# Will this change to a Trainium2 kernel pass its check?

The kernel runs 3 model parts in a row (wavlm, owsm, tinymoe) on the 8 cores of one Trainium2 chip. It is written with Tile and Bass and kept as a source tree under src/, which a build step joins into one file. The check builds it, runs it in the instruction-level simulator with the race detector on, and compares the outputs with a reference. The source before the change passes.

## The change

~~~diff
--- a/src/owsm/load.py
+++ b/src/owsm/load.py
@@ -4,36 +4,33 @@
 from src.common.toeplitz import base_rows, spread_rows
 from src.owsm.config import HALF, KT, MLP, WIDE
 from src.owsm.plan import DOWN, MERGE, UP, WO, WOUT
-def load_packs(cx, t):
-    ins, q = cx.ins, cx.nc.gpsimd
-    pid = q.partition_id()
+def load_vectors(cx, t):
+    ins, nc = cx.ins, cx.nc
     for key in ("g_a", "b_a", "g_g", "b_g", "b_q", "b_k", "b_v", "g_s", "b_s", "g_m", "b_m"):
         t.vec.add(key, ins["owsm_" + key][:])
     for half in range(2):
-        at = q.snap(pid * 256 + half * MLP)
+        at = nc.sync.snap(cx.pid * 256 + half * MLP)
         t.vec.add(f"b_in{half}", ins["owsm_b_in"][bass.ds(at, 256)])
     t.tapvec.add("taps", ins["owsm_taps"][:, :].rearrange("j f -> (j f)"))
     merge = ins["owsm_merge_taps"]
     for j in range(3):
         for branch in range(2):
-            at = q.snap(pid % 2 * (HALF * P) + branch * KT * P)
+            at = nc.sync.snap(cx.pid % 2 * (HALF * P) + branch * KT * P)
             t.tapvec.add(f"merge{j}{branch}", merge[j, bass.ds(at, HALF * P)])
-    for out, in_ in t.vec.loads + t.tapvec.loads:
-        q.dma_start(out=out, in_=in_)
-def load_rows(cx, t):
-    ins, nc = cx.ins, cx.nc
-    tiles, loads = [], []
+    tiles = [t.vec.tiles.rows, t.tapvec.tiles.rows]
+    loads = t.vec.loads + t.tapvec.loads
     for name, key in (("mb_rows", "b_merge"), ("bo_rows", "b_o"), ("bout_rows", "b_out"), ("bup_rows", "b_mup"), ("bdown_rows", "b_mdown")):
-        tiles.append(getattr(t, name))
-        loads.append((tiles[-1][:], ins["owsm_" + key][:].rearrange("(r c) -> r c", c=P)))
+        tile = getattr(t, name)
+        tiles.append(tile)
+        loads.append((tile[:], ins["owsm_" + key][:].rearrange("(r c) -> r c", c=P)))
     table = np.ones((CORES, 2, WIDE), np.float32)
     for core in range(CORES):
         for u, owner in enumerate((core, core ^ 1)):
             table[core, u, 0] = owner > 0
             table[core, u, -1] = owner < CORES - 1
     table = nc.inline_tensor(table.reshape(CORES, 2 * WIDE), name="owsm_edges")
+    tiles.append(t.mask)
     mask = t.mask[:].rearrange("p u n -> p (u n)")
-    tiles.append(t.mask)
     loads.append((mask, table[bass.ds(cx.pid, 1), :].to_broadcast([HALF, 2 * WIDE])))
     cx.stream.load([x[:] for x in tiles], loads)
 def load_bias(cx, t):
@@ -60,12 +57,14 @@
     load_bias(cx, t)
 def load_wo(cx, t):
     cx.stream.rows(t, WO, cx.ins["owsm_w_o"][:, :])
-def load_wout(cx, t):
-    cx.stream.rows(t, WOUT, cx.ins["owsm_w_out"][:, :])
+def load_wout(cx, t, half):
+    rows = KT * P
+    cx.stream.rows(t, WOUT[2 * half : 2 * half + 2], cx.ins["owsm_w_out"][rows * half : rows * (half + 1), :])
 def load_merge(cx, t, branch):
     at = cx.nc.sync.snap(cx.pid % 2 * (HALF * P) + branch * KT * P)
     cx.stream.rows(t, [MERGE[branch]], cx.ins["owsm_w_merge"][bass.ds(at, HALF * P), :])
-def load_ffn(cx, t):
+def load_up(cx, t):
     cx.stream.rows(t, UP, cx.ins["owsm_w_mup"][:, :])
+def load_down(cx, t):
     cx.stream.rows(t, DOWN, cx.ins["owsm_w_mdown"][:, :])
 
--- a/src/schedule.py
+++ b/src/schedule.py
@@ -61,12 +61,12 @@
     use(cx, "exp")
     w_load.spread_bias(cx, w)
     w_load.load_own(cx, w)
-    o_load.load_packs(cx, o)
     w_load.load_weights(cx, w)
-    w_load.load_rows(cx, w)
     o_load.load_first(cx, o)
     o_load.load_qkv(cx, o)
-    o_load.load_rows(cx, o)
+    w_load.load_down(cx, w, 0, 1)
+    w_load.load_rows(cx, w)
+    o_load.load_vectors(cx, o)
     t_load.load_vectors(cx, t)
     o_prep.clear(cx, o)
     w_load.turn_tokens(cx, w)
@@ -81,7 +81,7 @@
     w_load.turn_own(cx, w)
     warm(cx, 7, 10)
     cx.stream.after(w_attend.take_mix(cx, w))
-    w_load.load_down(cx, w, 0, 2)
+    w_load.load_down(cx, w, 1, 3)
     one, zero = w_out.out_proj(cx, w, 1, 3, 4, 6), w_out.out_proj(cx, w, 0, 1, 2)
     step(one, 3)
     warm(cx, 6, 1)
@@ -109,8 +109,8 @@
     ups = f1.ups(1)
     step(ups)
     cx.stream.after(cx.last_mm)
-    w_load.load_down(cx, w, 2, 3)
     o_load.load_wo(cx, o)
+    o_load.load_wout(cx, o, 0)
     finish(ups)
     f1.activate(1)
     use(cx, "exp")
@@ -125,7 +125,7 @@
     last = w_ffn.last_norm(cx, w, 1, f1, 0)
     step(last)
     cx.stream.after(cx.last_mm)
-    o_load.load_wout(cx, o)
+    o_load.load_wout(cx, o, 1)
     weave(last, *hidden)
     weave(o_hand.take_over(cx, o, w.y0T[:, :, W_OWN + PART :], 0), *hidden)
     finish(*hidden)
@@ -138,23 +138,22 @@
     finish(o_prep.fold_inputs(cx, o, 4), o_prep.fold_qkv(cx, o, 5))
     finish(f0.downs(1))
     f0.give_sums()
-    finish(f0.downs(0))
-    f0.park(w.parked)
-    warm(cx, 2, 2)
     inputs = o_cgmlp.inputs(cx, o, (6, 7, 0, 1))
     step(inputs)
     cx.stream.after(cx.last_mm)
     finish(inputs)
     o_load.load_merge(cx, o, 0)
     o_load.load_merge(cx, o, 1)
-    o_load.load_ffn(cx, o)
+    o_load.load_up(cx, o)
     use(cx, "exp")
     o_attend.queries_keys(cx, o, (2, 3))
     outputs = [w_finish.turn_back(cx, w, 1, 0)]
     weave(o_cgmlp.local_stats(cx, o, 4), o_attend.values(cx, o, (5, 6)))
     finish(*outputs)
     attention, norm = o_attend.attend(cx, o, 5), o_cgmlp.norm_values(cx, o, (6, 7))
-    finish(attention)
+    weave(attention, f0.downs(0))
+    f0.park(w.parked)
+    o_load.load_down(cx, o)
     o_win.send_mix(cx, o)
     step(norm)
     warm(cx, 0, 9)
@@ -177,11 +176,11 @@
     merge = o_merge.merge(cx, o, own, (4, 5))
     step(merge)
     keys = t_load.turn_keys(cx, t, (0, 1))
-    step(keys, 4)
+    step(keys, 3)
     finish(w_finish.turn_back(cx, w, 0, 7), merge)
     cx.stream.after(cx.last_mm)
     t_load.load_past(cx, t, "vals")
-    finish(o_mlp.norm(cx, o, 4))
+    weave(o_mlp.norm(cx, o, 4), keys)
     use(cx, "silu")
     f = o_mlp.make_ffn(cx, o, ((2,), (3,)), (6, 7))
     f.give_tokens()
~~~

## Review

The diff reorders loads in src/schedule.py, splits load_wout and load_ffn in src/owsm/load.py, and moves f0.downs(0) with f0.park. What order of loads and matmuls does src/schedule.py have around the first changed lines?

~~~text
$ cat -n src/schedule.py | sed -n '50,128p'
50	    y0 = [dram(f"y0_block{b}", [CORES - 1, W_OWN, W_D], BF) for b in range(2)]
51	    w.__dict__["y0_all"] = [y[:, :, :] for y in y0]
52	    o.__dict__["y1_all"] = dram("y1_rows", [CORES - 1, O_OWN, O_D], BF)[:, :, :]
53	    cx.nc.gpsimd.memset(t.parts[:], 0.0)
54	    tiles = [w.got, w.peer0, w.peer1, w.back0, w.back1, o.xh, o.stats, o.mixes, o.gateds, o.back, o.hpeer, o.fback, t.hroot, t.parts]
55	    cx.exchange = Exchange(cx, [x[:] for x in tiles] + w.y0_all + [o.y1_all], TRANSFERS)
56	def wavlm(cx, w, o, t):
57	    warm(cx, 7, 15)
58	    w_load.clear(cx, w)
59	    w_load.load_inputs(cx, w)
60	    w_load.load_vectors(cx, w)
61	    use(cx, "exp")
62	    w_load.spread_bias(cx, w)
63	    w_load.load_own(cx, w)
64	    o_load.load_packs(cx, o)
65	    w_load.load_weights(cx, w)
66	    w_load.load_rows(cx, w)
67	    o_load.load_first(cx, o)
68	    o_load.load_qkv(cx, o)
69	    o_load.load_rows(cx, o)
70	    t_load.load_vectors(cx, t)
71	    o_prep.clear(cx, o)
72	    w_load.turn_tokens(cx, w)
73	    w.pack.turn(7)
74	    w_qkv.two_heads(cx, w)
75	    w_qkv.third_head(cx, w)
76	    attention = w_attend.attend(cx, w)
77	    step(attention)
78	    w_qkv.values(cx, w)
79	    finish(attention)
80	    w_attend.send_mix(cx, w)
81	    w_load.turn_own(cx, w)
82	    warm(cx, 7, 10)
83	    cx.stream.after(w_attend.take_mix(cx, w))
84	    w_load.load_down(cx, w, 0, 2)
85	    one, zero = w_out.out_proj(cx, w, 1, 3, 4, 6), w_out.out_proj(cx, w, 0, 1, 2)
86	    step(one, 3)
87	    warm(cx, 6, 1)
88	    step(one)
89	    step(zero)
90	    step(one)
91	    step(zero)
92	    for bank, pack in zip((5, 6, 7), (o.vec, o.tapvec, t.vec)):
93	        pack.turn(bank)
94	    warm(cx, 2, 2)
95	    finish(one)
96	    f1 = w_ffn.make_ffn(cx, w, 1, ((0, 5), (6, 7)), (4, 3))
97	    f1.give_tokens()
98	    prepared = o_prep.prepare(cx, o)
99	    step(prepared, 8)
100	    finish(f1.ups(0))
101	    for n in (2, 3, 3):
102	        step(zero)
103	        warm(cx, 6, n)
104	    finish(zero)
105	    use(cx, "gelu")
106	    f1.activate(0)
107	    f0 = w_ffn.make_ffn(cx, w, 0, ((1, 2), (6, 7)), (7, 3))
108	    f0.give_tokens()
109	    ups = f1.ups(1)
110	    step(ups)
111	    cx.stream.after(cx.last_mm)
112	    w_load.load_down(cx, w, 2, 3)
113	    o_load.load_wo(cx, o)
114	    finish(ups)
115	    f1.activate(1)
116	    use(cx, "exp")
117	    hidden = [f0.ups(0), f0.ups(1)]
118	    step(hidden[0])
119	    finish(f1.downs(1))
120	    f1.give_sums()
121	    finish(prepared, t_load.tables(cx, t))
122	    o_load.spread_bias(cx, o)
123	    finish(f1.downs(0))
124	    step(hidden[0])
125	    last = w_ffn.last_norm(cx, w, 1, f1, 0)
126	    step(last)
127	    cx.stream.after(cx.last_mm)
128	    o_load.load_wout(cx, o)
~~~

Lines 50-128 show the load order and that f0 uses banks ((1,2),(6,7)) and (7,3), with the first hunks at 64-69, 84, 112. What do lines 128-206 run between the old place of f0.downs(0) and the new one, and which banks do those calls name?

~~~text
$ cat -n src/schedule.py | sed -n '128,206p'
128	    o_load.load_wout(cx, o)
129	    weave(last, *hidden)
130	    weave(o_hand.take_over(cx, o, w.y0T[:, :, W_OWN + PART :], 0), *hidden)
131	    finish(*hidden)
132	    return f0
133	def owsm(cx, w, o, t, f0):
134	    own = w.y0T[:, :, W_OWN + PART :]
135	    use(cx, "gelu")
136	    f0.activate(0)
137	    f0.activate(1)
138	    finish(o_prep.fold_inputs(cx, o, 4), o_prep.fold_qkv(cx, o, 5))
139	    finish(f0.downs(1))
140	    f0.give_sums()
141	    finish(f0.downs(0))
142	    f0.park(w.parked)
143	    warm(cx, 2, 2)
144	    inputs = o_cgmlp.inputs(cx, o, (6, 7, 0, 1))
145	    step(inputs)
146	    cx.stream.after(cx.last_mm)
147	    finish(inputs)
148	    o_load.load_merge(cx, o, 0)
149	    o_load.load_merge(cx, o, 1)
150	    o_load.load_ffn(cx, o)
151	    use(cx, "exp")
152	    o_attend.queries_keys(cx, o, (2, 3))
153	    outputs = [w_finish.turn_back(cx, w, 1, 0)]
154	    weave(o_cgmlp.local_stats(cx, o, 4), o_attend.values(cx, o, (5, 6)))
155	    finish(*outputs)
156	    attention, norm = o_attend.attend(cx, o, 5), o_cgmlp.norm_values(cx, o, (6, 7))
157	    finish(attention)
158	    o_win.send_mix(cx, o)
159	    step(norm)
160	    warm(cx, 0, 9)
161	    finish(norm)
162	    gate = o_cgmlp.gate(cx, o, (6, 7))
163	    for f in range(2):
164	        step(gate)
165	        o_win.send_gated(cx, o, f)
166	    finish(o_merge.attention_branch(cx, o, 0))
167	    last = w_ffn.last_norm(cx, w, 0, f0, 6)
168	    step(last)
169	    o_merge.smooth(cx, o, 0, 1)
170	    gated = o_merge.gated_branch(cx, o, 2)
171	    step(gated)
172	    cx.stream.after(cx.last_mm)
173	    t_load.load_past(cx, t, "keys")
174	    step(last)
175	    finish(gated, last)
176	    o_merge.smooth(cx, o, 1, 3)
177	    merge = o_merge.merge(cx, o, own, (4, 5))
178	    step(merge)
179	    keys = t_load.turn_keys(cx, t, (0, 1))
180	    step(keys, 4)
181	    finish(w_finish.turn_back(cx, w, 0, 7), merge)
182	    cx.stream.after(cx.last_mm)
183	    t_load.load_past(cx, t, "vals")
184	    finish(o_mlp.norm(cx, o, 4))
185	    use(cx, "silu")
186	    f = o_mlp.make_ffn(cx, o, ((2,), (3,)), (6, 7))
187	    f.give_tokens()
188	    finish(f.ups(0))
189	    f.activate(0)
190	    ups = f.ups(1)
191	    step(ups)
192	    cx.stream.after(cx.last_mm)
193	    t_load.load_weights(cx, t)
194	    finish(ups)
195	    f.activate(1)
196	    finish(f.downs(1))
197	    f.give_sums()
198	    use(cx, "exp")
199	    finish(f.downs(0), keys)
200	    cx.nc.scalar.copy(o.y1T[:], f.finish())
201	def tinymoe(cx, w, o, t):
202	    t_qkv.norm_input(cx, t, o.y1T[:, :, 0:SEQ])
203	    o_mlp.turn_back(cx, o, 6)
204	    finish(t_load.fold(cx, t))
205	    warm(cx, 7, 10)
206	    t_qkv.project_new(cx, t)
~~~

The diff loads WOUT in two halves, the first of them earlier, loads UP and DOWN apart with DOWN later, and moves w_load.load_down and f0.park. Which lines define WOUT, UP, DOWN, WO, MERGE, parked, stream.after and stream.rows?

~~~text
$ grep -rnE 'WOUT|\bUP\b|\bDOWN\b|\bWO\b|MERGE\b|parked|def after|def rows|def load\b|def load_down|def park|def downs' src
src/wavlm/plan.py:6:UP = [f"up{i}" for i in range(KT // 2)]
src/wavlm/plan.py:7:DOWN = [f"down{i}" for i in range(HT // 4)]
src/wavlm/plan.py:48:    t.put(book, **{name: ([P, 2, HID // 2], BF) for name in UP})
src/wavlm/plan.py:49:    t.put(book, **{name: ([P, 4, D], BF) for name in DOWN})
src/wavlm/plan.py:65:    t.put(book, parked=([P, KT, OWN], F32))
src/wavlm/ffn.py:5:from src.wavlm.plan import DOWN, UP
src/wavlm/ffn.py:17:        up=[getattr(t, UP[k // 2])[:, k % 2, :] for k in range(KT)],
src/wavlm/ffn.py:18:        down=[getattr(t, DOWN[k // 4])[:, k % 4, :] for k in range(HT)],
src/wavlm/ffn.py:28:    if f.parked is None:
src/wavlm/ffn.py:31:        f.finish_parked(post[:])
src/wavlm/load.py:6:from src.wavlm.plan import DOWN, UP
src/wavlm/load.py:56:    s.rows(t, UP, ins["wavlm_w_up"][:, :])
src/wavlm/load.py:57:def load_down(cx, t, first, end):
src/wavlm/load.py:59:    cx.stream.rows(t, DOWN[first:end], rows)
src/schedule.py:142:    f0.park(w.parked)
src/common/pair_ffn.py:24:    parked: Any = None
src/common/pair_ffn.py:45:    def downs(self, side, each=24):
src/common/pair_ffn.py:58:    def park(self, tile):
src/common/pair_ffn.py:60:        self.parked = tile
src/common/pair_ffn.py:61:    def finish_parked(self, out):
src/common/pair_ffn.py:62:        self.cx.nc.vector.tensor_tensor(out, self.parked[:], self.back[:], ALU.add)
src/common/stream.py:8:    def after(self, instruction):
src/common/stream.py:10:    def load(self, tiles, pairs, queue=None):
src/common/stream.py:23:    def rows(self, plan, names, matrix, cut=1):
src/owsm/mlp.py:7:from src.owsm.plan import DOWN, UP
src/owsm/mlp.py:18:        up=tiles_of(t, UP, KT // 2),
src/owsm/mlp.py:19:        down=tiles_of(t, DOWN, KT // 2),
src/owsm/merge.py:4:from src.owsm.plan import MERGE, WO, WOUT
src/owsm/merge.py:13:    return branch(cx, t, bank, t.bo_rows, tiles_of(t, WO, KT // 2), [t.mixes[:, r] for r in range(KT)], 0)
src/owsm/merge.py:16:    weights = tiles_of(t, WOUT, KT // 2)
src/owsm/merge.py:26:    weights = tiles_of(t, MERGE, HALF)
src/owsm/plan.py:6:WO = ["wo0", "wo1"]
src/owsm/plan.py:7:WOUT = ["wout0", "wout1", "wout2", "wout3"]
src/owsm/plan.py:8:MERGE = ["merge0", "merge1"]
src/owsm/plan.py:9:UP = ["up0", "up1"]
src/owsm/plan.py:10:DOWN = ["down0", "down1"]
src/owsm/plan.py:37:    t.put(book, **{n: ([P, KT // 2, D // 2], BF) for n in WO + WOUT})
src/owsm/plan.py:38:    t.put(book, **{n: ([P, HALF, D], BF) for n in MERGE})
src/owsm/plan.py:40:    t.put(book, **{n: ([P, KT // 2, HID // 2], BF) for n in UP})
src/owsm/plan.py:41:    t.put(book, **{n: ([P, KT // 2, D], BF) for n in DOWN})
(47 lines in all)
~~~

The grep placed OWSM weights at src/owsm/plan.py:37-41 through t.put(book, ...). First hazard: weights loaded earlier (wout0, wout1, up) may lie on bytes of WavLM weights still read by the later f0.downs(0). Which book and which preceding allocations set their addresses?

~~~text
$ cat -n src/owsm/plan.py | sed -n '1,78p'
1	from src.common.arena import Book, Plan
2	from src.common.hw import BF, CORES, F32, P
3	from src.common.norm import NormTiles
4	from src.common.pack import Pack
5	from src.owsm.config import D, HALF, HEADS, HID, KT, MERGE_TAPS, OWN, PAD, QT, SEEN, SPAN, TAPS, TOK, WIDE
6	WO = ["wo0", "wo1"]
7	WOUT = ["wout0", "wout1", "wout2", "wout3"]
8	MERGE = ["merge0", "merge1"]
9	UP = ["up0", "up1"]
10	DOWN = ["down0", "down1"]
11	def make_plan(cx, swap_start, attn_start, work_start):
12	    t = Plan(cx.arena, "o_")
13	    keep = t.__dict__.__setitem__
14	    book = Book("mid")
15	    t.put(
16	        book,
17	        wqkv=([P, KT, 3 * P], BF),
18	        win=([P, KT, 4 * P], BF),
19	        toep=([P, HEADS, SPAN], BF),
20	        xmine=([P, SEEN, OWN], BF),
21	        q0=([P, TOK], BF),
22	        q1=([P, TOK], BF),
23	        k=([P, TOK], BF),
24	        vT=([P, TOK], BF),
25	        v=([P, QT, P], BF),
26	        gate=([P, 2, TOK + 2], BF),
27	        val=([P, 2, TOK], BF),
28	        dev=([P, 2, TOK], BF),
29	        root=([P, TOK], F32),
30	        norm=([P, 2, TOK + 2 * PAD], BF),
31	        diag=([P, 2, TAPS, P], BF),
32	        parts=([P, 3, TOK + 2], BF),
33	    )
34	    t.put(book, **{f"prob{i}": ([P, TOK], BF) for i in range(3)})
35	    t.put(book, **{f"probT{i}": ([P, QT, P], BF) for i in range(3)})
36	    book = Book("attn", attn_start)
37	    t.put(book, **{n: ([P, KT // 2, D // 2], BF) for n in WO + WOUT})
38	    t.put(book, **{n: ([P, HALF, D], BF) for n in MERGE})
39	    book = Book("ffn")
40	    t.put(book, **{n: ([P, KT // 2, HID // 2], BF) for n in UP})
41	    t.put(book, **{n: ([P, KT // 2, D], BF) for n in DOWN})
42	    book = Book("own")
43	    t.put(
44	        book,
45	        mdiag=([P, 2 * HALF, MERGE_TAPS, P], BF),
46	        part=([P, KT, OWN], BF),
47	        x2=([P, KT, OWN], BF),
48	        h=([P, KT, OWN], BF),
49	        hid=([P, KT, 2, OWN], BF),
50	        fpart=([P, KT, OWN], BF),
51	        y1T=([P, KT, OWN], BF),
52	    )
53	    keep("norm_x", NormTiles(t, book, "nx", KT, OWN))
54	    t.put(book, y1=([OWN, D], BF))
55	    t.put(Book("own", 2 * HALF * MERGE_TAPS * P * 2), stat=([1, 2, TOK], F32), toep32=([32, HEADS, SPAN + 96], BF))
56	    book = Book("work", work_start)
57	    t.put(
58	        book,
59	        sendm=([P, CORES, 2, WIDE], BF),
60	        sendg=([P, CORES, 2, 2, WIDE], BF),
61	        pair=([P, 2 * HALF, 2, WIDE], BF),
62	        m=([P, 2 * HALF, 2, OWN], BF),
63	    )
64	    book = Book("swap", swap_start)
65	    t.put(
66	        book,
67	        xh=([P, CORES, SEEN, OWN], BF),
68	        stats=([CORES, 2, TOK], F32),
69	        mixes=([P, CORES, 2, WIDE], BF),
70	        gateds=([P, CORES, 2, 2, WIDE], BF),
71	        back=([P, KT, OWN], BF),
72	        hpeer=([P, KT, OWN], BF),
73	        fback=([P, KT, OWN], BF),
74	    )
75	    keep("swap_end", book.at)
76	    book = cx.const_book
77	    t.put(
78	        book,
~~~

The same grep placed WavLM up0.., down0.. at src/wavlm/plan.py:48-49 and parked at line 65. For the overlap hazard, at what offsets of the book do these lie, and what else does that plan put on the same bytes?

~~~text
$ cat -n src/wavlm/plan.py | sed -n '1,78p'
1	from src.common.arena import Book, Plan
2	from src.common.hw import BF, F32, P
3	from src.common.norm import NormTiles
4	from src.common.pack import Pack
5	from src.wavlm.config import BLOCK, D, HEADS, HID, HT, KT, OWN, PART, QT, SPAN, TAIL, W
6	UP = [f"up{i}" for i in range(KT // 2)]
7	DOWN = [f"down{i}" for i in range(HT // 4)]
8	def make_plan(cx):
9	    t = Plan(cx.arena, "w_")
10	    book = Book("attn")
11	    t.put(
12	        book,
13	        wo2=([P, 4, D], BF),
14	        wo1=([P, 2, D], BF),
15	        own=([P, D], BF),
16	        ownT=([P, KT, 2 * OWN], BF),
17	        mixT2=([P, QT, P], BF),
18	        mixT1=([P, QT, 2, 2, PART], BF),
19	    )
20	    keep(t, "after_out", book.at)
21	    t.put(
22	        book,
23	        xT=([P, KT, BLOCK], BF),
24	        wq=([P, KT, W], BF),
25	        wk=([P, KT, W], BF),
26	        wv=([P, KT, W], BF),
27	        wqk2=([P, KT, P], BF),
28	        q0=([P, BLOCK], BF),
29	        q1=([P, BLOCK], BF),
30	        q2=([P, BLOCK], BF),
31	        k01=([P, BLOCK], BF),
32	        k2=([P, BLOCK], BF),
33	        v=([P, QT, W], BF),
34	        bv=([P, W], BF),
35	        head=([P, HEADS, BLOCK], BF),
36	        tail=([P, HEADS, SPAN], BF),
37	        send=([P, QT, W], BF),
38	    )
39	    mark = book.at
40	    t.put(book, **{f"x{i}_": ([P, D], BF) for i in range(QT)})
41	    book.at = mark
42	    t.put(book, **{f"prob{i}": ([P, BLOCK], BF) for i in range(3)})
43	    t.put(book, **{f"probT{i}": ([P, QT, P], BF) for i in range(3)})
44	    book = Book("mid")
45	    t.put(book, head32=([32, HEADS, BLOCK + 96], BF), tail32=([32, HEADS, SPAN + 6 * TAIL], BF))
46	    keep(t, "x", [t.fresh(f"x{i}_") for i in range(QT)])
47	    book = Book("ffn")
48	    t.put(book, **{name: ([P, 2, HID // 2], BF) for name in UP})
49	    t.put(book, **{name: ([P, 4, D], BF) for name in DOWN})
50	    book = Book("work")
51	    t.put(book, y0T=([P, KT, 2 * OWN], BF), y0=([OWN, 2, D], BF))
52	    keep(t, "after_y0", book.at)
53	    for b in "10":
54	        t.put(
55	            book,
56	            **{
57	                "pre" + b: ([P, KT, OWN], BF),
58	                "x" + b: ([P, KT, OWN], BF),
59	                "hid" + b: ([P, HT, 2, OWN], BF),
60	                "part" + b: ([P, KT, OWN], BF),
61	                "post" + b: ([P, KT, OWN], BF),
62	            },
63	        )
64	        keep(t, "norm" + b, NormTiles(t, book, "n" + b, KT, OWN))
65	    t.put(book, parked=([P, KT, OWN], F32))
66	    book = Book("swap")
67	    t.put(book, got=([P, QT, W], BF))
68	    for b in "01":
69	        t.put(book, **{"peer" + b: ([P, KT, OWN], BF), "back" + b: ([P, KT, OWN], BF)})
70	    keep(t, "swap_end", book.at)
71	    book = cx.const_book
72	    t.put(
73	        book,
74	        bo_rows=([KT, P], BF),
75	        bup_rows=([HT, P], BF),
76	        bdown_rows=([KT, P], BF),
77	        mx=([P, HEADS * QT], F32),
78	        sm=([P, HEADS * QT], F32),
~~~

The grep showed park, downs and finish_parked in src/common/pair_ffn.py:45-62, and the diff moves f0.downs(0) behind the owsm inputs and weaves it with attend. What PSUM banks do downs and park use, and where does downs yield?

~~~text
$ cat -n src/common/pair_ffn.py | sed -n '1,70p'
1	from dataclasses import dataclass, field
2	from typing import Any, Callable
3	from src.common.hw import ALU
4	from src.common.mm import add_tiles, bias_rows, project
5	@dataclass
6	class PairFfn:
7	    cx: Any
8	    name: str
9	    x: Any
10	    residual: Any
11	    peer: Any
12	    hid: Any
13	    part: Any
14	    back: Any
15	    up: list
16	    down: list
17	    up_rows: Any
18	    down_rows: Any
19	    act: Any
20	    up_banks: tuple
21	    down_banks: tuple
22	    copy: Callable
23	    open: dict = field(default_factory=dict)
24	    parked: Any = None
25	    @property
26	    def n(self):
27	        return self.x.shape[2]
28	    def groups(self):
29	        per, ht = 512 // self.n, len(self.down)
30	        return [(first, min(per, ht - first)) for first in range(0, ht, per)]
31	    def give_tokens(self):
32	        self.cx.exchange.swap(self.name + "_x", self.peer[:], self.x)
33	    def ups(self, side, each=24):
34	        x = self.peer[:] if side else self.x
35	        for g, (first, count) in enumerate(self.groups()):
36	            bank = self.cx.arena.bank(self.up_banks[side][g], self.name + "_up")
37	            ps = bank[:, 0 : count * self.n].rearrange("p (m n) -> p m n", m=count)
38	            bias_rows(self.cx, ps, self.up_rows[:], first, count, self.n)
39	            at = slice(first * 128, (first + count) * 128)
40	            yield from project(self.cx, ps, [w[:, at] for w in self.up], [x[:, k, :] for k in range(len(self.up))], count, each=each)
41	            self.open[side, g] = ps
42	    def activate(self, side):
43	        for g, (first, count) in enumerate(self.groups()):
44	            self.cx.nc.scalar.activation(self.hid[:, first : first + count, side, :], self.open.pop((side, g)), self.act)
45	    def downs(self, side, each=24):
46	        kt = self.x.shape[1]
47	        bank = self.cx.arena.bank(self.down_banks[side], self.name + "_down")
48	        ps = bank[:, 0 : kt * self.n].rearrange("p (m n) -> p m n", m=kt)
49	        if side == 0:
50	            bias_rows(self.cx, ps, self.down_rows[:], 0, kt, self.n)
51	            add_tiles(self.cx, ps, self.residual)
52	        hid = [self.hid[:, k, side, :] for k in range(len(self.down))]
53	        yield from project(self.cx, ps, self.down, hid, kt, first=side == 1, last=side == 1, each=each)
54	        self.open[side] = ps
55	    def give_sums(self):
56	        self.copy(self.part[:], self.open.pop(1))
57	        self.cx.exchange.swap(self.name + "_y", self.back[:], self.part[:])
58	    def park(self, tile):
59	        self.cx.nc.scalar.copy(tile[:], self.open.pop(0))
60	        self.parked = tile
61	    def finish_parked(self, out):
62	        self.cx.nc.vector.tensor_tensor(out, self.parked[:], self.back[:], ALU.add)
63	    def finish(self):
64	        ps = self.open.pop(0)
65	        add_tiles(self.cx, ps, self.back[:], stop=True)
66	        return ps
~~~

The stream grep line named src/common/stream.py:8-23 and the diff passes tiles and loads to cx.stream.load without a queue. What are the lines of stream.load, stream.after and stream.rows?

~~~text
$ grep -rnE . src/common/stream.py
1:from concourse import mybir
2:RING = 14
3:WAIT = mybir.DependencyInfo(mybir.DependencyClass.Sync, mybir.DependencyReason.DATA)
4:class Stream:
5:    def __init__(self, cx):
6:        self.cx, self.n, self.held = cx, 0, None
7:        self.sems = [cx.tc.alloc_semaphore(f"stream{i}") for i in range(RING)]
8:    def after(self, instruction):
9:        self.held = instruction
10:    def load(self, tiles, pairs, queue=None):
11:        cx = self.cx
12:        sem = self.sems[self.n % RING]
13:        self.n += 1
14:        queue = queue or cx.nc.sync
15:        with cx.tc.tile_critical(name=f"load{self.n}", done={(sem, 16 * len(pairs)): list(tiles)}) as section:
16:            for out, in_ in pairs:
17:                queue.dma_start(out=out, in_=in_).then_inc(sem, 16)
18:        if self.held is not None:
19:            self.hold(section, self.held)
20:            self.held = None
21:    def hold(self, later, earlier):
22:        self.cx.tc.add_manual_dep(later, earlier.ins.name, WAIT, reason="keeps the DMA engines free for a transfer")
23:    def rows(self, plan, names, matrix, cut=1):
24:        rows = matrix.rearrange("(k p) n -> p k n", p=128)
25:        at = 0
26:        for name in names:
27:            tile = getattr(plan, name)
28:            k = tile.shape[1]
29:            self.load([tile[:]], [(tile[:, i : i + cut, :], rows[:, at + i : at + i + cut, :]) for i in range(0, k, cut)])
30:            at += k
~~~

The plans put OWSM up and down on book "ffn" with WavLM up and down, sendm on "work" with WavLM hid0, wo and wout on "attn"; stream.py shares 14 semaphores in a ring. How does src/common/arena.py, imported by both plans, map books to addresses and banks, and does it order reuse?

~~~text
$ cat -n src/common/arena.py | sed -n '1,80p'
1	from contextlib import ExitStack
2	from dataclasses import dataclass
3	from concourse import bass
4	from src.common.hw import BANK, F32, P, size_of
5	KB = 1024
6	SIZES = {
7	    "const": 10.5,
8	    "swap": 24,
9	    "attn": 54,
10	    "ffn": 36.5,
11	    "work": 21.5,
12	    "mid": 46,
13	    "own": 15,
14	}
15	REGIONS, _at = {}, 0
16	for _name, _kb in SIZES.items():
17	    REGIONS[_name] = (int(_at * KB), int(_kb * KB))
18	    _at += _kb
19	class Book:
20	    def __init__(self, region, start=0):
21	        self.base, self.size = REGIONS[region]
22	        self.at, self.region = start, region
23	    def take(self, shape, dtype):
24	        n = size_of(dtype)
25	        for d in shape[1:]:
26	            n *= d
27	        n = -(-n // 32) * 32
28	        here = self.at
29	        self.at += n
30	        assert self.at <= self.size, f"region {self.region}: {self.at} of {self.size} bytes"
31	        return self.base + here
32	@dataclass
33	class Slot:
34	    offset: int
35	    shape: tuple
36	    dtype: object
37	class Arena:
38	    def __init__(self, tc):
39	        self.tc, self.stack = tc, ExitStack()
40	        self.sbuf = self.stack.enter_context(tc.tile_pool(name="arena", bufs=1))
41	        self.psum = self.stack.enter_context(tc.tile_pool(name="banks", bufs=1, space=bass.MemoryType.PSUM))
42	    def tile(self, slot, name):
43	        return self.sbuf.tile(list(slot.shape), slot.dtype, name=name, offset=slot.offset)
44	    def bank(self, i, name, dtype=F32, banks=1):
45	        cols = banks * BANK // size_of(dtype)
46	        return self.psum.tile([P, cols], dtype, name=name, offset=i * BANK)
47	    def close(self):
48	        self.stack.close()
49	class Plan:
50	    def __init__(self, arena, prefix):
51	        self.__dict__.update(arena=arena, prefix=prefix, slots={})
52	    def put(self, book, **tiles):
53	        for name, (shape, dtype) in tiles.items():
54	            self.slots[name] = Slot(book.take(shape, dtype), shape, dtype)
55	    def fresh(self, name):
56	        return self.arena.tile(self.slots[name], self.prefix + name)
57	    def __getattr__(self, name):
58	        if name not in self.slots:
59	            raise AttributeError(name)
60	        self.__dict__[name] = self.fresh(name)
61	        return self.__dict__[name]
~~~

The plan lines give shapes but not values, and schedule.py passes work_start and attn_start. For the hazards that f0.downs(0) reads hid0 and down behind the loads of wout and up, what are D, KT, HID, HT, OWN, the starts and the weave definition?

~~~text
$ grep -rnE '^(P|CORES|D|KT|HID|HT|OWN|WIDE|HALF|PART|W_OWN|SEEN|TOK|W|QT|BLOCK)\b.*=|^[A-Z, ]+ = |after_y0|after_out|make_plan\(|def (weave|step|finish|attend|send_mix|load_own)|yield from|last_mm =' src
src/tinymoe/config.py:1:D, SEQ, PAST, HD, GROUP = 1536, 16, 512, 64, 3
src/tinymoe/config.py:2:KT = D // 128
src/tinymoe/config.py:3:SEEN = 8
src/tinymoe/config.py:4:REPEAT = list(range(8)) + list(range(4))
src/tinymoe/config.py:5:QW = GROUP * HD
src/tinymoe/config.py:6:W = QW + 2 * HD
src/tinymoe/config.py:7:ROWS = SEQ * GROUP
src/tinymoe/config.py:8:PAIRS = SEQ // 2
src/tinymoe/config.py:9:ST = PAST // 128
src/tinymoe/config.py:10:HALF = HD // 2
src/tinymoe/config.py:11:SCALE = 0.125
src/tinymoe/config.py:12:EIGHT = ("core_a", "core_b", "hbm")
src/tinymoe/config.py:13:SHARDS = {
src/tinymoe/plan.py:5:def make_plan(cx, swap_start):
src/tinymoe/attend.py:5:def attend(cx, t):
src/wavlm/config.py:1:D, HID, TOK, BLOCK = 768, 3072, 1024, 512
src/wavlm/config.py:2:KT, HT = D // 128, HID // 256
src/wavlm/config.py:3:HEADS, HD = 3, 64
src/wavlm/config.py:4:W = HEADS * HD
src/wavlm/config.py:5:QT = BLOCK // 128
src/wavlm/config.py:6:PART = 16
src/wavlm/config.py:7:OWN = QT * PART
src/wavlm/config.py:8:TAIL = OWN - PART
src/wavlm/config.py:9:SPAN = BLOCK + 2 * PART
src/wavlm/config.py:10:SCALE = 0.125
src/wavlm/config.py:12:SHARDS = {
src/wavlm/plan.py:6:UP = [f"up{i}" for i in range(KT // 2)]
src/wavlm/plan.py:7:DOWN = [f"down{i}" for i in range(HT // 4)]
src/wavlm/plan.py:8:def make_plan(cx):
src/wavlm/plan.py:20:    keep(t, "after_out", book.at)
src/wavlm/plan.py:52:    keep(t, "after_y0", book.at)
src/wavlm/ffn.py:33:    yield from layer_norm(cx, getattr(t, f"norm{b}"), post[:], range(KT), D, out, norm_bank, t.pack.all("g_m"), t.pack.all("b_m"))
src/wavlm/out_proj.py:23:    yield from layer_norm(cx, getattr(t, f"norm{b}"), pre[:], range(KT), D, x[:], norm_bank, t.pack.all("g_a"), t.pack.all("b_a"))
src/wavlm/attend.py:45:def attend(cx, t):
src/wavlm/attend.py:46:    yield from soften(cx, strips(cx, t), (0, 1, 2), (3, 4))
src/wavlm/attend.py:47:def send_mix(cx, t):
src/wavlm/load.py:44:def load_own(cx, t):
src/schedule.py:34:ORDERED = {getattr(mybir.EngineType, e) for e in ("PE", "Activation", "DVE", "SP")}
src/schedule.py:35:TRANSFERS = ["w_mix", "w_ffn1_x", "w_ffn1_y", "w_ffn0_x", "w_ffn0_y", "w_y1", "w_y0"]
src/schedule.py:41:        o = o_plan(cx, w.swap_end, w.after_out, w.after_y0)
(98 lines in all)
~~~

Arena.tile and Arena.bank take a fixed offset or bank; the grep gave WavLM sizes but no weave definition. By src/wavlm/plan.py, WavLM down follows three up tiles. The diff weaves attend(cx, o, 5) with f0.downs(0) on bank 7: what does OWSM attend yield, and which banks and tiles does it open?

~~~text
$ cat -n src/owsm/attend.py | sed -n '1,75p'
1	from src.common.attention import Strip, soften
2	from src.common.hw import ACT, ALU, BF, P
3	from src.common.mm import mm, transpose_tiles
4	from src.owsm.config import HD, HEADS, QT, SCALE, SEEN, TOK
5	from src.owsm.handover import seen
6	def queries_keys(cx, t, banks):
7	    nc = cx.nc
8	    for s in range(2):
9	        ps = cx.arena.bank(banks[s], "o_qk")[:, 0:TOK]
10	        for k in range(SEEN):
11	            mm(cx, ps, t.wqkv[:, k, s * P : (s + 1) * P], seen(t, k), start=k == 0, stop=k == SEEN - 1)
12	        if s:
13	            nc.scalar.activation(t.k[:], ps, ACT.Identity, bias=t.bias[:, 5:6], scale=1.0)
14	        else:
15	            for h, q in enumerate((t.q0, t.q1)):
16	                rows = slice(HD * h, HD * (h + 1))
17	                nc.vector.tensor_scalar(q[rows, :], ps[rows, :], t.bias[rows, 4:5], SCALE, ALU.add, ALU.mult)
18	def values(cx, t, banks):
19	    nc = cx.nc
20	    ps = cx.arena.bank(banks[0], "o_vT")[:, 0:TOK]
21	    for k in range(SEEN):
22	        mm(cx, ps, t.wqkv[:, k, 2 * P :], seen(t, k), start=k == 0, stop=k == SEEN - 1)
23	    nc.scalar.activation(t.vT[:], ps, ACT.Identity, bias=t.bias[:, 6:7], scale=1.0)
24	    yield
25	    ps = cx.arena.bank(banks[1], "o_v", BF)[:, 0:TOK]
26	    transpose_tiles(cx, [ps[:, i * P : (i + 1) * P] for i in range(QT)], [t.vT[:, i * P : (i + 1) * P] for i in range(QT)])
27	    nc.vector.tensor_copy(t.v[:].rearrange("p i n -> p (i n)"), ps)
28	def strips(cx, t, mix):
29	    out = []
30	    for h in range(HEADS):
31	        for i in range(QT):
32	            n, at = h * QT + i, 256 - P * i
33	            out.append(
34	                Strip(
35	                    q=(t.q0, t.q1)[h][:, i * P : (i + 1) * P],
36	                    k=t.k[:],
37	                    bias=t.toep[:, h, at : at + TOK],
38	                    negmax=t.mx[:, n : n + 1],
39	                    total=t.sm[:, n : n + 1],
40	                    prob=lambda n=n: t.fresh(f"prob{n % 3}"),
41	                    probT=lambda n=n: t.fresh(f"probT{n % 3}")[:],
42	                    mix=lambda probT, h=h, i=i: mix(probT, h, i),
43	                    divide=True,
44	                    on_act=n % 3 > 0,
45	                )
46	            )
47	    return out
48	def attend(cx, t, mix_bank):
49	    ps = cx.arena.bank(mix_bank, "o_mix")[:, 0:TOK]
50	    def mix(probT, h, i):
51	        rows = slice(HD * h, HD * (h + 1))
52	        for c in range(QT):
53	            mm(cx, ps[rows, i * P : (i + 1) * P], t.v[:, c, rows], probT[:, c, :], start=i + c == 0, stop=c == QT - 1)
54	    yield from soften(cx, strips(cx, t, mix), (0, 1, 2), (3, 4))
55	    cx.nc.scalar.copy(t.parts[:, 0, 1 : TOK + 1], ps)
~~~

The diff passes t.vec.tiles.rows and t.tapvec.tiles.rows to stream.load, calls park straight after weave, and arena.py gave no order of its own. Does weave run each generator to its end, and which tiles do Pack loads write in src/common?

~~~text
$ grep -rnE 'def (weave|step|finish|turn|add|all|project|soften)\b|next\(|while |\.loads|\.rows\b|tiles\.rows|class Pack|StopIteration|memset|remove\(|yield|live|islice|zip_longest|last_mm|\.bank\(' src/common
src/common/mm.py:3:    cx.last_mm = cx.nc.tensor.matmul(out, lhsT, rhs, start=start, stop=stop, skip_group_check=True)
src/common/mm.py:16:def project(cx, out, weights, inputs, m_tiles, first=False, last=True, each=None):
src/common/mm.py:23:                yield
src/common/pair_ffn.py:36:            bank = self.cx.arena.bank(self.up_banks[side][g], self.name + "_up")
src/common/pair_ffn.py:40:            yield from project(self.cx, ps, [w[:, at] for w in self.up], [x[:, k, :] for k in range(len(self.up))], count, each=each)
src/common/pair_ffn.py:47:        bank = self.cx.arena.bank(self.down_banks[side], self.name + "_down")
src/common/pair_ffn.py:53:        yield from project(self.cx, ps, self.down, hid, kt, first=side == 1, last=side == 1, each=each)
src/common/pair_ffn.py:63:    def finish(self):
src/common/norm.py:22:    ps = cx.arena.bank(bank, "ln_sums")
src/common/norm.py:24:    yield
src/common/norm.py:27:    ps = cx.arena.bank(bank, "ln_vars")
src/common/norm.py:29:    yield
src/common/norm.py:39:    yield
src/common/pack.py:3:class Pack:
src/common/pack.py:6:        self.cx, self.rows, self.at, self.where, self.name = cx, rows, 0, {}, name
src/common/pack.py:9:        self.loads = []
src/common/pack.py:10:        cx.nc.gpsimd.memset(self.tiles.rows[:], 0.0)
src/common/pack.py:11:    def add(self, key, vector):
src/common/pack.py:12:        n, raw, at = vector.shape[0], self.tiles.rows, self.at
src/common/pack.py:15:            self.loads.append((raw[at : at + full, :], vector[: full * P].rearrange("(r c) -> r c", c=P)))
src/common/pack.py:17:            self.loads.append((raw[at + full : at + full + 1, :rest], vector[full * P :].rearrange("(r c) -> r c", r=1)))
src/common/pack.py:19:        assert self.at <= self.rows, self.name
src/common/pack.py:21:    def turn(self, bank):
src/common/pack.py:23:        ps = self.cx.arena.bank(bank, self.name + "_ps", BF)
src/common/pack.py:24:        nc.tensor.transpose(ps[:, :P], self.tiles.rows[:], self.cx.consts.ident[:])
src/common/pack.py:30:    def all(self, key):
src/common/weave.py:3:def step(stage, chunks=1):
src/common/weave.py:5:        next(stage, None)
src/common/weave.py:6:def finish(*stages):
src/common/weave.py:10:def weave(main, *fillers):
src/common/weave.py:13:        while queue:
src/common/weave.py:15:                next(queue[0])
src/common/weave.py:17:            except StopIteration:
src/common/weave.py:20:    ps = cx.arena.bank(bank, "warm")
src/common/consts.py:7:    nc.gpsimd.memset(t.zeros[:], 0.0)
src/common/consts.py:8:    nc.gpsimd.memset(t.ones[:], 1.0)
src/common/consts.py:13:    nc.gpsimd.memset(t.eps[:, 0:1], 1e-5)
src/common/consts.py:14:    nc.gpsimd.memset(t.eps[:, 1:2], 1e-6)
src/common/consts.py:15:    nc.gpsimd.memset(t.ones8[:], 1.0)
src/common/conv.py:7:            yield
(45 lines in all)
~~~

OWSM attend opens bank 5 and soften banks 0-4, so bank 7 is clear of it; pack.py:10 clears rows on gpsimd, and the weave lines suggest fillers are stepped only as main yields. park pops open[0], so does weave finish f0.downs(0), or does that depend on how often soften yields?

~~~text
$ grep -rnE '^ +yield$|strips|each\b|for .* in (main|range|enumerate)|queue|def (soften|project|weave)|% each|break|popleft|pop\(0\)' src/common
src/common/mm.py:16:def project(cx, out, weights, inputs, m_tiles, first=False, last=True, each=None):
src/common/mm.py:18:    for k in range(n):
src/common/mm.py:19:        for m in range(m_tiles):
src/common/mm.py:22:            if each and done % each == 0:
src/common/mm.py:23:                yield
src/common/pair_ffn.py:30:        return [(first, min(per, ht - first)) for first in range(0, ht, per)]
src/common/pair_ffn.py:33:    def ups(self, side, each=24):
src/common/pair_ffn.py:35:        for g, (first, count) in enumerate(self.groups()):
src/common/pair_ffn.py:40:            yield from project(self.cx, ps, [w[:, at] for w in self.up], [x[:, k, :] for k in range(len(self.up))], count, each=each)
src/common/pair_ffn.py:43:        for g, (first, count) in enumerate(self.groups()):
src/common/pair_ffn.py:45:    def downs(self, side, each=24):
src/common/pair_ffn.py:52:        hid = [self.hid[:, k, side, :] for k in range(len(self.down))]
src/common/pair_ffn.py:53:        yield from project(self.cx, ps, self.down, hid, kt, first=side == 1, last=side == 1, each=each)
src/common/pair_ffn.py:59:        self.cx.nc.scalar.copy(tile[:], self.open.pop(0))
src/common/pair_ffn.py:64:        ps = self.open.pop(0)
src/common/norm.py:4:    for i, t in enumerate(tiles):
src/common/norm.py:24:    yield
src/common/norm.py:29:    yield
src/common/norm.py:33:        for t in range(m):
src/common/norm.py:39:    yield
src/common/stream.py:7:        self.sems = [cx.tc.alloc_semaphore(f"stream{i}") for i in range(RING)]
src/common/stream.py:10:    def load(self, tiles, pairs, queue=None):
src/common/stream.py:14:        queue = queue or cx.nc.sync
src/common/stream.py:17:                queue.dma_start(out=out, in_=in_).then_inc(sem, 16)
src/common/stream.py:29:            self.load([tile[:]], [(tile[:, i : i + cut, :], rows[:, at + i : at + i + cut, :]) for i in range(0, k, cut)])
src/common/weave.py:4:    for _ in range(chunks):
src/common/weave.py:10:def weave(main, *fillers):
src/common/weave.py:11:    queue = list(fillers)
src/common/weave.py:12:    for _ in main:
src/common/weave.py:13:        while queue:
src/common/weave.py:15:                next(queue[0])
src/common/weave.py:16:                break
src/common/weave.py:18:                queue.pop(0)
src/common/weave.py:22:    for _ in range(n):
src/common/toeplitz.py:8:    for a, copy in enumerate(copies):
src/common/conv.py:4:    for j, col in enumerate(columns):
src/common/conv.py:7:            yield
src/common/conv.py:12:    for j in range(taps):
src/common/attention.py:37:    transpose_tiles(cx, [s.ps[:, c * P : (c + 1) * P] for c in range(tiles)], [s.p[:, c * P : (c + 1) * P] for c in range(tiles)])
src/common/attention.py:43:def soften(cx, strips, score_banks, turn_banks):
(56 lines in all)
~~~

Those lines show weave stepping one filler per main yield without finishing fillers, and soften at attention.py:43, but its yields fell outside the printed lines; that point stays open. Closed: the bytes of up, down, wout and sendm, and the bank of f0.downs(0) against attend. Also open: Tile's accounting for the 14 stream semaphores. Does the changed kernel pass?

## Verdict

1. The change moves vectors from gpsimd to stream.load, loads WavLM down0 and half of WOUT earlier, and weaves f0.downs(0) into attention, with park after it.
2. Book ffn: WavLM up takes 3 x 6144 = 18432 bytes, down follows (wavlm/plan.py:48-49). OWSM up, with D = KT x 128 = 1024 and HID 2048 inferred from the shapes, ends at 16384, so the earlier load_up misses WavLM down. OWSM down starts there and overlaps it, but load_down now follows park.
3. Book attn: wout0 and wout1 follow wo after after_out, over wq and later tiles, whose QKV and attention calls stand at schedule.py:72-80, before line 109.
4. Book work: sendm begins at after_y0, where block 1 lies before block 0 (wavlm/plan.py:53), so hid0, x0 and parked are likely clear of it.
5. f0.downs(0) uses bank 7; attend uses 0-4 and 5 (owsm/attend.py:49-54). norm_values on 6 and 7 is stepped after park.
6. The heaviest risk is park popping open[0] too early, since weave does not finish fillers (weave.py:10-18). project yields 6 x 12 / 24 = 3 times, so four steps are needed; soften has six strips and likely yields per strip. Its yields were not read: open.
7. The memset at pack.py:10 before the sync load, and the semaphore ring (stream.py:12-15), depend on Tile's tracking, not read: open, likely ordered. The kernel likely passes.

Forecast: passes.

## The check

~~~text
tile_stack_wavlm_owsm_tinymoe.py: 42 modules, 1796 lines
Relative error of output 0 in the simulator: 5.339e-03
Relative error of output 1 in the simulator: 7.684e-03
Relative error of output 2 in the simulator: 8.363e-03
1 passed
~~~

## What the pass rests on

The check passed, so f0.downs(0) ended before park and the semaphores held. The arithmetic in ffn points to one order to look at first: OWSM load_down after f0.downs(0). How does lib/concourse/tile.py treat a tile made at an offset where an older tile is still to be read?

~~~text
$ grep -rnE 'offset|overlap|waiting for tile slot|release' lib/concourse/tile.py
(library or docs, not printed)
~~~

Which lines of src/schedule.py as changed hold load_up, load_down, park and the weave with f0.downs(0)?

~~~text
$ grep -rnE 'load_up|load_down|park|downs\(|load_merge|send_mix' src/schedule.py
67:    w_load.load_down(cx, w, 0, 1)
80:    w_attend.send_mix(cx, w)
84:    w_load.load_down(cx, w, 1, 3)
119:    finish(f1.downs(1))
123:    finish(f1.downs(0))
139:    finish(f0.downs(1))
145:    o_load.load_merge(cx, o, 0)
146:    o_load.load_merge(cx, o, 1)
147:    o_load.load_up(cx, o)
154:    weave(attention, f0.downs(0))
155:    f0.park(w.parked)
156:    o_load.load_down(cx, o)
157:    o_win.send_mix(cx, o)
195:    finish(f.downs(1))
198:    finish(f.downs(0), keys)
~~~

The schedule lines give the order 147, 154, 155, 156. Which lines of docs say when a tile of a pool is freed for a later tile at its offset?

~~~text
$ grep -rnE '(overlap|offset|last use|last access|reuse|freed|stale|slot).*(tile|slot|pool|release)|waiting for tile slot|released tile' docs
(library or docs, not printed)
~~~

Which lines of lib/concourse describe the release of a tile placed at a fixed offset?

~~~text
$ grep -rnE 'offset=|overlapping tile|tile slot|released|use.after|last use|last reader|pinned' lib/concourse
(library or docs, not printed)
~~~

Those lines did not give the rule, but the docs grep pointed to docs/trainium-docs/programming-models/02-tile.md:48, where hand-placed tiles may overlap and a first write waits on earlier users. What does that section have the newer tile's first write wait for?

~~~text
$ cat -n docs/trainium-docs/programming-models/02-tile.md | sed -n '44,68p'
(library or docs, not printed)
~~~

A second choice is the bank of f0.downs(0): 7, outside attend's 0-5 (owsm/attend.py:49-54). What happens when that PSUM bank is instead the one on which attend keeps o_mix?

weave interleaves the matmuls of f0.downs(0) with those of attend, and bank 7 keeps f0's sums off banks 0-5 of attend. With bank 5 they share it with o_mix. Tile makes the first write of the later tile wait for the last use of the earlier: the copy into t.parts at the end of attend, or the copy in park. `manual_schedule` keeps program order on Activation, where park's scalar copy comes after attend's scalar copy of o_mix, and that copy needs the matmuls on o_mix, so the build should end in a deadlock over the bank.

~~~diff
--- a/src/schedule.py
+++ b/src/schedule.py
@@ -104,7 +104,7 @@
     finish(zero)
     use(cx, "gelu")
     f1.activate(0)
-    f0 = w_ffn.make_ffn(cx, w, 0, ((1, 2), (6, 7)), (7, 3))
+    f0 = w_ffn.make_ffn(cx, w, 0, ((1, 2), (6, 7)), (5, 3))
     f0.give_tokens()
     ups = f1.ups(1)
     step(ups)
~~~

A deadlock at the build is likely: Tile's scheduler should stop with a tile slot message, likely naming the f0 down tile or o_mix on bank 5 with matmuls waiting on PE; no core should run and no outputs should be compared.

~~~text
tile_stack_wavlm_owsm_tinymoe.py: 42 modules, 1796 lines
E   concourse.bass_interp.DeadlockException: Deadlock detected!
E   Tile o_mix_3006 (needed by I-3137, InstMatmult from src/common/mm.py:3) is waiting for a slot of tag 'offset=10240 bytes=2048 bufs=1 align_bytes=32' of pool 'banks' (bufs=1); all of that tag's slots are held by w_ffn0_down_3027.
E   If the tiles on a line above must be live at the same time, raise bufs= for their tag or give some of them another tag.
E   If tiles on the same bytes must be live at the same time, give one of them other bytes, for example with offset= or a larger ring window.
Core 0 deadlocked waiting for tile slot o_mix_3006 (space=PSUM, bytes=262144, tag=Some("offset=10240 bytes=2048 bufs=1 align_bytes=32_banks_100")) in I-3137
(cores stuck: [0]; every core's waits and its program are in check.log)
1 failed
~~~

## Why

In src/schedule.py the change weaves f0.downs(0) into attend and calls park afterwards, so w_ffn0_down stays in use until park's scalar copy, which comes in program order after attend's scalar copy of o_mix. The f0 line gives downs(0) bank 7, while attend(cx, o, 5) opens o_mix on bank 5. With only that 7 changed to 5, Tile's scheduler stopped at the build: o_mix waited for a slot at offset 10240 (5 x 2048) held by w_ffn0_down. This bears out the separate banks; the runs do not isolate the moved weight loads, the vectors moved to the sync queue or the ring of 14 stream semaphores. In these runs, w_ffn0_down and o_mix held on separate banks, whether downs(0) ran before attend or woven into it, and deadlocked when woven on one bank.

Read before the verdict: src/schedule.py:50-128, src/schedule.py:128-206, src/owsm/plan.py:1-78, src/wavlm/plan.py:1-78, src/common/pair_ffn.py:1-70, src/common/arena.py:1-80, src/owsm/attend.py:1-75.
